# Will this change to a Trainium2 kernel pass its check?

The kernel runs 3 model parts in a row (ast, sdxl, stablelm) on the 8 cores of one Trainium2 chip. It is written with Tile and Bass and kept as a source tree under src/, which a build step joins into one file. The check builds it, runs it in the instruction-level simulator with the race detector on, and compares the outputs with a reference. The source before the change passes.

## The change

~~~diff
--- a/src/common/section.py
+++ b/src/common/section.py
@@ -52,6 +52,8 @@
         self.count[engine] += 1
         return Token(engine, self.count[engine])
     def do(self, engine, call, *args, needs=(), **kwargs):
+        if engine == "pool" and self.count[engine]:
+            needs = (*needs, Token(engine, self.count[engine]))
         self.need(engine, *needs)
         self.touch(engine, (*args, *kwargs.values()))
         return self.mark(engine, call(*args, **kwargs))
--- a/src/stablelm/attention.py
+++ b/src/stablelm/attention.py
@@ -1,15 +1,12 @@
-from src.common import heads
+from src.common.banks import Banks
 from src.common.gathered import Gathered
-from src.common.heads import SCALE
-from src.common.matmul import Wide, accumulate
 from src.common.norm import normalize, turn
-from src.common.project import weights_first
-from src.common.shapes import ACT, ALU, AXIS, CORES, F32, HEAD, PART, SHARD, blocks
-from src.common.softmax import exponential, masked, mix, negated_max, to_row
-from src.stablelm import config as cfg, rotary
+from src.common.section import Section
+from src.common.shapes import CORES, HEAD, PART, SHARD
+from src.stablelm import config as cfg
+from src.stablelm.causal import Heads
 from src.stablelm.plan import EARLIEST, MEETINGS, ROWS
-SPAN = -(-cfg.TOKENS // cfg.SENT)
-CUTS = blocks(cfg.TOKENS, 2 * cfg.SENT)
+from src.stablelm.project import BLOCKS, Projection
 def norm(env, cols):
     x, before = env.tile("l.x"), env.tile("y1")
     width = before.shape[1]
@@ -19,57 +16,41 @@
     normalize(env, x[:], normed[:], cfg.EPS, env.tile("work1"))
     turn(env, normed[:], columns.mine, lambda k: cols.col("g_a", k), lambda k: cols.col("b_a", k), columns.half, slice(1, SHARD, 2))
     columns.send()
-def qkv(env, cols):
-    source, weight = Gathered(env, "l", cfg.COLS), env.tile("l.wqkv")
-    def product(columns):
-        out = weights_first(env, weight, columns, cfg.COLS, lambda k, _: source.tokens(k, slice(0, SPAN)), 1, SPAN * cfg.SENT)
-        return out.piece(0)[:, : cfg.TOKENS]
-    for j in range(2 * cfg.MINE // PART):
-        kind, first = ("k", 2 * j) if j < 2 else ("q", 2 * j - 4)
-        out = product(slice(j * PART, (j + 1) * PART))
-        dst = env.tile(kind)
-        def store(rows, straight, crossed):
-            slot = first + rows.start // HEAD
-            env.nc.vector.tensor_tensor(out=dst[:HEAD, slot, : cfg.TOKENS], in0=straight, in1=crossed, op=ALU.add)
-        rotary.turn(env, out, cols.col(f"b_{kind}", j % 2), 1.0 if kind == "k" else SCALE, j, store)
-    for j in range(cfg.MINE // PART):
-        at = 2 * cfg.MINE + j * PART
-        value, vt = product(slice(at, at + PART)), env.tile(f"vt{j}")[:, : cfg.TOKENS]
-        env.nc.scalar.activation(vt, value, ACT.Identity, bias=cols.col("b_v", j))
-        heads.turn_values(env, vt, slice(2 * j, 2 * j + 2), CUTS)
-def attend(env):
-    for slot in range(cfg.HEADS):
-        out = env.tile(f"l.m{slot // 2}")[slot % 2 * HEAD : (slot % 2 + 1) * HEAD, :]
-        head(env, slot, out)
-    env.exchange.gather([(env.tile(f"l.mall{i}")[:], env.tile(f"l.m{i}")[:]) for i in range(cfg.MINE // PART)])
-def head(env, slot, out):
-    n, mask = cfg.TOKENS, env.tile("l.mask")
-    q, k, v = env.tile("q")[:, slot, :n], env.tile("k")[:, slot, :n], env.tile("v")
-    weights, rinv, neg = (env.tile(f"{name}{slot % 2}") for name in ("weights", "rinv", "neg"))
-    for b, (at, size) in enumerate(CUTS):
-        scores = Wide(env, size, 1, at + size)
-        masked(env, scores.piece(0), q[:, at : at + size], k[:, : at + size], at, mask[:size, 0, :size])
-        negated_max(env, neg[:size, b : b + 1], scores.piece(0), AXIS.X)
-    to_row(env, [neg[:size, b : b + 1] for b, (_, size) in enumerate(CUTS)], q[HEAD : HEAD + 1])
-    for b, (at, size) in enumerate(CUTS):
-        scores = Wide(env, size, 1, n - at)
-        masked(env, scores.piece(0), k[:, at : at + size], q[:, at:], 0, mask[:size, 1, :size])
-        exponential(env, weights[:size, b, at:n], scores.piece(0))
-    mix(env, out, rinv, [(v[:size, b, slot, :], weights[:size, b, at:n], at) for b, (at, size) in enumerate(CUTS)])
+def attend(env, cols):
+    mixed = [env.tile(f"l.m{j}") for j in range(BLOCKS)]
+    outs = [mixed[i // 2][i % 2 * HEAD : (i % 2 + 1) * HEAD, :] for i in range(cfg.HEADS)]
+    with Section(env, "l_attention") as s:
+        banks = Banks(env)
+        work = Projection(s, banks, cols, Gathered(env, "l", cfg.COLS))
+        work.products()
+        s.finish_all(work.last, env.tile("l.wqkv"), *work.source.every)
+        heads = Heads(s, banks, work.ready, outs)
+        heads.run()
+        for j, tile in enumerate(mixed):
+            s.finish(tile, heads.mixed[2 * j], heads.mixed[2 * j + 1])
+def send(env):
+    env.exchange.gather([(env.tile(f"l.mall{j}")[:], env.tile(f"l.m{j}")[:]) for j in range(BLOCKS)])
 def out(env):
     weight, before, odd = env.tile("l.wo"), env.tile("y1.all"), env.tile("l.odd")
-    column, waves = (env.pid * cfg.MINE) % before.shape[2], []
-    for b, (at, size) in enumerate(ROWS):
-        rows, y = env.arena.psum("one", [PART, 512], F32), env.tile(f"l.y{b}")
-        starts = [(r, EARLIEST + start) for block, r, start in MEETINGS if block == b]
-        pairs = [(odd[:, start : start + size], env.columns(before[:, r, :], column, cfg.MINE)) for r, start in starts]
-        pairs += [(env.tile(f"l.mall{i}")[:, r, at : at + size], weight[:, 2 * r + i, :]) for i in (0, 1) for r in range(CORES)]
-        accumulate(env, rows[:size, : cfg.MINE], pairs)
-        env.nc.vector.tensor_copy(y[:size, :], rows[:size, : cfg.MINE])
-        waves.append((env.tile(f"l.yall{b}")[:size], y[:size, :]))
-    env.exchange.gather(waves)
+    column = (env.pid * cfg.MINE) % before.shape[2]
+    with Section(env, "l_out") as s:
+        banks = Banks(env)
+        out = [banks.flat(b)[:size, : cfg.MINE] for b, (_, size) in enumerate(ROWS)]
+        for b, (_, size) in enumerate(ROWS):
+            starts = [(r, EARLIEST + start) for block, r, start in MEETINGS if block == b]
+            s.accumulate(out[b], [(odd[:, start : start + size], env.columns(before[:, r, :], column, cfg.MINE)) for r, start in starts], stop=False, mark=False)
+        for j in range(BLOCKS):
+            for b, (at, size) in enumerate(ROWS):
+                last = j == BLOCKS - 1
+                pairs = [(env.tile(f"l.mall{j}")[:, r, at : at + size], weight[:, 2 * r + j, :]) for r in range(CORES)]
+                made = s.accumulate(out[b], pairs, start=False, stop=last, mark=last)
+                if last:
+                    y = env.tile(f"l.y{b}")
+                    s.finish(y, s.do("dve", env.nc.vector.tensor_copy, y[:size, :], out[b], needs=(made,)))
 def end(env):
+    env.exchange.gather([(env.tile(f"l.yall{b}")[:size], env.tile(f"l.y{b}")[:size]) for b, (_, size) in enumerate(ROWS)])
     for b, (at, size) in enumerate(ROWS):
         every = env.tile(f"l.yall{b}")
         env.nc.sync.dma_start(out=env.outs[2][at : at + size, :].rearrange("p (r c) -> p r c", r=CORES), in_=every[:size])
+assert PART == 2 * HEAD
 
--- /dev/null
+++ b/src/stablelm/causal.py
@@ -0,0 +1,80 @@
+from src.common.shapes import ACT, ALU, AXIS, HEAD, PART
+from src.stablelm import config as cfg
+from src.stablelm.plan import ROWS
+N = cfg.TOKENS
+LATE = 256
+class Heads:
+    def __init__(self, s, banks, ready, outs):
+        self.s, self.env, self.banks, self.ready, self.outs = s, s.env, banks, ready, outs
+        self.mask, self.ident = s.env.tile("l.mask"), s.env.tile("ident")
+        self.least, self.row, self.weighed, self.summed, self.mixed = {}, {}, {}, {}, {}
+    def work(self, name, i):
+        return self.env.tile(f"{name}{i % 2}")
+    def masked(self, out, lhs, rhs, at, kind, needs):
+        size = out.shape[0]
+        self.s.matmul(out, lhs, rhs, True, False, needs)
+        return self.s.matmul(out[:, at : at + size], self.ident[:size, :size], self.mask[:size, kind, :size], False, True, mark=True)
+    def score(self, i, b):
+        s, (at, size), bank = self.s, ROWS[b], b % 2
+        out = self.banks.flat(bank)[:size, : at + size]
+        q, k = self.env.tile("q")[:, i, at : at + size], self.env.tile("k")[:, i, : at + size]
+        made = self.masked(out, q, k, at, 0, (self.ready["q", i], self.ready["k", i], *self.banks.needs(bank)))
+        neg = self.work("neg", i)[:size, b : b + 1]
+        self.least[i] = s.do("dve", self.env.nc.vector.tensor_reduce, out=neg, in_=out, axis=AXIS.X, op=ALU.max, negate=True, needs=(made,))
+        self.banks.release(bank, 1, self.least[i])
+    def turn(self, i):
+        s, bank = self.s, 6 + i % 2
+        row, needs = self.banks.flat(bank)[:1, :N], (self.least[i], *self.banks.needs(bank))
+        for b, (at, size) in enumerate(ROWS):
+            turned = s.matmul(row[:, at : at + size], self.work("neg", i)[:size, b : b + 1], self.ident[:size, :size], needs=needs, mark=b == len(ROWS) - 1)
+        self.row[i] = s.do("act", self.env.nc.scalar.copy, self.env.tile("q")[HEAD : HEAD + 1, i, :N], row, needs=(turned,))
+        self.banks.release(bank, 1, self.row[i])
+    def place(self, i, b):
+        first = 2 + i % 2 * 2
+        return (first, 0) if b == 0 else (first + 1, (b - 1) * LATE)
+    def weigh(self, i):
+        s, weights, outs, made = self.s, self.work("weights", i), [], []
+        for b, (at, size) in enumerate(ROWS):
+            bank, column = self.place(i, b)
+            outs.append(self.banks.flat(bank)[:size, column : column + N - at])
+            needs = (self.row[i], *(self.banks.needs(bank) if column == 0 else ()))
+            made.append(self.masked(outs[b], self.env.tile("k")[:, i, at : at + size], self.env.tile("q")[:, i, at:N], 0, 1, needs))
+        for b, (at, size) in enumerate(ROWS):
+            needs = (made[0] if b == 0 else made[-1], self.summed.get(i - 2))
+            token = s.do("act", self.env.nc.scalar.activation, weights[:size, b, at:N], outs[b], ACT.Exp, needs=needs)
+            self.weighed[i, b] = token
+        for b in range(len(ROWS)):
+            self.banks.release(self.place(i, b)[0], 1, token)
+    def sum(self, i):
+        s, weights, bank = self.s, self.work("weights", i), 6 + i % 2
+        for b, (at, size) in enumerate(ROWS):
+            needs = (self.weighed[i, b], self.ready["v", i // 2], *(self.banks.needs(bank) if b == 0 else ()))
+            last = b == len(ROWS) - 1
+            self.summed[i] = s.matmul(self.banks.flat(bank)[:, at:N], self.env.tile("v")[:size, b, i, :], weights[:size, b, at:N], b == 0, last, needs, last)
+    def divide(self, i):
+        s, nc, rinv, sums = self.s, self.env.nc, self.work("rinv", i)[:, :N], self.banks.flat(6 + i % 2)
+        log = s.do("act", nc.scalar.activation, rinv, sums[HEAD:, :N], ACT.Ln, needs=(self.summed[i], self.mixed.get(i - 2)))
+        inverse = s.do("act", nc.scalar.activation, rinv, rinv, ACT.Exp, scale=-1.0, needs=(log,))
+        self.mixed[i] = s.do("dve", nc.vector.tensor_tensor, out=self.outs[i], in0=sums[:HEAD, :N], in1=rinv, op=ALU.mult, needs=(inverse,))
+        self.banks.release(6 + i % 2, 1, self.mixed[i], inverse)
+    def ahead(self, i, *blocks):
+        if i < len(self.outs):
+            for b in blocks:
+                self.score(i, b)
+    def follow(self, i):
+        self.ahead(i + 1, 0)
+        self.turn(i)
+        self.ahead(i + 1, 1)
+    def run(self):
+        self.ahead(0, 0, 1, 2)
+        self.follow(0)
+        for i in range(len(self.outs)):
+            self.weigh(i)
+            if i:
+                self.divide(i - 1)
+            self.ahead(i + 1, 2)
+            self.sum(i)
+            if i + 1 < len(self.outs):
+                self.follow(i + 1)
+        self.divide(len(self.outs) - 1)
+
--- a/src/stablelm/layer.py
+++ b/src/stablelm/layer.py
@@ -5,10 +5,10 @@
     cols = weights.Vectors(env)
     return {
         "l.vectors": lambda: (rotary.load(env), cols.load()),
-        "l.tables": lambda: rotary.tables(env),
+        "l.tables": lambda: rotary.tables(env, cols),
         "l.norm": lambda: attention.norm(env, cols),
-        "l.qkv": lambda: attention.qkv(env, cols),
-        "l.attn": lambda: attention.attend(env),
+        "l.qkv": lambda: attention.attend(env, cols),
+        "l.attn": lambda: attention.send(env),
         "l.out": lambda: attention.out(env),
         "l.end": lambda: attention.end(env),
     }
--- a/src/stablelm/plan.py
+++ b/src/stablelm/plan.py
@@ -15,7 +15,7 @@
         Buffer("l.masks", [PART, 2, PART], F32, "l.vectors", "l.tables"),
         Buffer("l.pick", [cfg.TURNED // 2, PART], BF16, "l.tables", "l.tables"),
         Buffer("l.rotate", [PART, PART], BF16, "l.tables", "l.qkv"),
-        Buffer("l.mask", [PART, 2, PART], BF16, "l.tables", "l.attn"),
+        Buffer("l.mask", [PART, 2, PART], BF16, "l.tables", "l.qkv"),
         Buffer("l.odd.raw", [SHARD, WINDOW + PART], F32, "l.vectors", "l.tables"),
         Buffer("l.odd", [SHARD, WINDOW + PART], BF16, "l.tables", "l.out"),
         Buffer("l.cos", [PART, cfg.TOKENS], F32, "l.tables", "l.qkv"),
@@ -30,9 +30,10 @@
         *gathered.buffers("l", cfg.COLS, cfg.SENT, "l.norm", "l.qkv"),
         Buffer("l.wqkv", [PART, cfg.COLS, 3 * cfg.MINE], BF16, "s.up", "l.qkv"),
         Buffer("l.wo", [PART, cfg.COLS, cfg.MINE], BF16, "s.up", "l.out"),
-        *(Buffer(f"l.flat{i}", [PART, cfg.TOKENS], BF16, "l.qkv", "l.qkv") for i in (0, 1)),
-        *(Buffer(f"l.{n}{i}", [PART, cfg.TOKENS], F32, "l.qkv", "l.qkv") for i in (0, 1) for n in ("straight", "crossed")),
-        *(Buffer(f"l.m{i}", [PART, cfg.TOKENS], BF16, "l.attn", "l.out") for i in range(cfg.MINE // PART)),
+        *(Buffer(f"l.flat{i}", [PART, cfg.TOKENS], BF16, "l.qkv", "l.qkv") for i in range(4)),
+        *(Buffer(f"l.{n}{i}", [PART, cfg.TOKENS], F32, "l.qkv", "l.qkv") for i in range(4) for n in ("straight", "crossed")),
+        Buffer("l.qbias", [PART, 2], F32, "l.tables", "l.qkv"),
+        *(Buffer(f"l.m{i}", [PART, cfg.TOKENS], BF16, "l.qkv", "l.out") for i in range(cfg.MINE // PART)),
         *(Buffer(f"l.mall{i}", [PART, CORES, cfg.TOKENS], BF16, "l.attn", "l.out") for i in range(cfg.MINE // PART)),
         *(Buffer(f"l.y{b}", [PART, cfg.MINE], BF16, "l.out", "l.end") for b, _ in enumerate(ROWS)),
         *(Buffer(f"l.yall{b}", [PART, CORES, cfg.MINE], BF16, "l.out", "l.end") for b, _ in enumerate(ROWS)),
--- /dev/null
+++ b/src/stablelm/project.py
@@ -0,0 +1,51 @@
+from src.common.heads import SCALE
+from src.common.shapes import ACT, ALU, HEAD, PART
+from src.stablelm import config as cfg
+from src.stablelm.plan import ROWS
+SPAN = -(-cfg.TOKENS // cfg.SENT)
+WIDE = SPAN * cfg.SENT
+BLOCKS = cfg.MINE // PART
+ORDER = (("k", 0), ("q", 0), ("k", 1), ("q", 1), ("v", 0), ("v", 1))
+class Projection:
+    def __init__(self, s, banks, cols, source):
+        self.s, self.env, self.banks, self.cols, self.source = s, s.env, banks, cols, source
+        self.ready = {}
+    def products(self):
+        weight, depth = self.env.tile("l.wqkv"), cfg.COLS
+        for part in (range(depth // 2), range(depth // 2, depth)):
+            for bank, (kind, j) in enumerate(ORDER):
+                at = "kqv".index(kind) * cfg.MINE + j * PART
+                pairs = [(weight[:, k, at : at + PART], self.source.tokens(k, slice(0, SPAN))) for k in part]
+                end = part.stop == depth
+                made = self.s.accumulate(self.banks.flat(bank)[:, :WIDE], pairs, (), part.start == 0, end, end)
+                if end:
+                    self.last = made
+                    (self.values if kind == "v" else self.rotate)(kind, j, bank, made)
+    def rotate(self, kind, j, bank, made):
+        s, env, nc, n = self.s, self.env, self.env.nc, cfg.TOKENS
+        flat, straight, crossed = (env.tile(f"l.{name}{bank}") for name in ("flat", "straight", "crossed"))
+        bias, scale = (self.cols.col("b_k", j), 1.0) if kind == "k" else (env.tile("l.qbias")[:, j : j + 1], SCALE)
+        out = s.do("act", nc.scalar.activation, flat[:], self.banks.flat(bank)[:, :n], ACT.Identity, bias=bias, scale=scale, needs=(made,))
+        self.banks.release(bank, 1, out)
+        other = 6 + bank % 2
+        swapped = s.matmul(self.banks.flat(other)[:, :n], env.tile("l.rotate")[:], flat[:], needs=(out, *self.banks.needs(other)), mark=True)
+        cross = s.do("dve", nc.vector.tensor_tensor, out=crossed[:], in0=self.banks.flat(other)[:, :n], in1=env.tile("l.sin")[:], op=ALU.mult, needs=(swapped,))
+        self.banks.release(other, 1, cross)
+        along = s.do("pool", nc.gpsimd.tensor_tensor, out=straight[:], in0=flat[:], in1=env.tile("l.cos")[:], op=ALU.mult, needs=(out,))
+        for i, (engine, queue) in enumerate((("dve", nc.vector), ("pool", nc.gpsimd))):
+            rows, slot = slice(i * HEAD, (i + 1) * HEAD), 2 * j + i
+            token = s.do(engine, queue.tensor_tensor, out=env.tile(kind)[:HEAD, slot, :n], in0=straight[rows, :], in1=crossed[rows, :], op=ALU.add, needs=(along, cross))
+            self.ready[kind, slot] = token
+    def values(self, kind, j, bank, made):
+        s, env, nc, n = self.s, self.env, self.env.nc, cfg.TOKENS
+        vt, out = env.tile(f"vt{j}")[:, :n], self.banks.flat(bank)[:, : len(ROWS) * PART].rearrange("p (b c) -> p b c", c=PART)
+        flat = s.do("act", nc.scalar.activation, vt, self.banks.flat(bank)[:, :n], ACT.Identity, bias=self.cols.col("b_v", j), needs=(made,))
+        for b, (at, size) in enumerate(ROWS):
+            turned = s.matmul(out[:size, b, :], vt[:, at : at + size], env.tile("ident")[:], needs=(flat,), mark=b == len(ROWS) - 1)
+        whole = cfg.TOKENS // PART
+        for size, part in ((PART, slice(0, whole)), (cfg.TOKENS % PART, slice(whole, whole + 1))):
+            dst = env.tile("v")[:size, part, 2 * j : 2 * j + 2, :HEAD]
+            token = s.do("act", nc.scalar.copy, dst, out[:size, part, :].rearrange("p b (n e) -> p b n e", e=HEAD), needs=(turned,))
+        self.ready["v", j] = token
+        self.banks.release(bank, 1, token)
+
--- a/src/stablelm/rotary.py
+++ b/src/stablelm/rotary.py
@@ -1,5 +1,6 @@
 import numpy as np
 from src.common.consts import NEVER
+from src.common.heads import SCALE
 from src.common.shapes import ALU, BF16, F32, HEAD, PART, SHARD, blocks
 from src.stablelm import config as cfg
 from src.stablelm.plan import EARLIEST, WINDOW
@@ -26,8 +27,9 @@
     for i, name in enumerate(("cos", "sin")):
         for b, (at, size) in enumerate(blocks(cfg.TOKENS, PART)):
             nc.sync.dma_start(out=env.tile("l.angles")[:size, i, b, :], in_=env.ins[f"stablelm_{name}"][at : at + size, :])
-def tables(env):
+def tables(env, cols):
     nc, angles, turned, raw = env.nc, env.tile("l.angles"), env.tile("l.turned"), env.tile("l.raw")
+    nc.vector.tensor_scalar_mul(env.tile("l.qbias")[:], env.tile("l.cols")[:, cols.at["b_q"] : cols.at["b_q"] + 2], SCALE)
     nc.vector.tensor_copy(env.tile("l.odd")[:], env.tile("l.odd.raw")[:])
     nc.vector.tensor_copy(env.tile("l.mask")[:], env.tile("l.masks")[:])
     nc.vector.tensor_copy(env.tile("l.rotate")[:], raw[:, :PART])
@@ -41,14 +43,4 @@
         nc.tensor.matmul(spread[:, : cfg.TOKENS], lhsT=env.tile("l.pick")[:], rhs=turned[:, i, :], start=True, stop=True)
         rest = raw[:, 2 * PART + i : 2 * PART + i + 1]
         nc.vector.tensor_scalar(out=env.tile(f"l.{name}")[:], in0=spread[:, : cfg.TOKENS], scalar1=rest, scalar2=None, op0=ALU.add)
-def turn(env, psum, bias, scale, turnno, store):
-    nc = env.nc
-    flat, straight, crossed = (env.tile(f"l.{n}{turnno % 2}") for n in ("flat", "straight", "crossed"))
-    nc.vector.tensor_scalar(out=flat[:], in0=psum, scalar1=bias, scalar2=scale, op0=ALU.add, op1=ALU.mult)
-    swapped = env.arena.psum("one", [PART, 512], F32)
-    nc.tensor.matmul(swapped[:, : cfg.TOKENS], lhsT=env.tile("l.rotate")[:], rhs=flat[:], start=True, stop=True)
-    nc.vector.tensor_tensor(out=crossed[:], in0=swapped[:, : cfg.TOKENS], in1=env.tile("l.sin")[:], op=ALU.mult)
-    nc.gpsimd.tensor_tensor(out=straight[:], in0=flat[:], in1=env.tile("l.cos")[:], op=ALU.mult)
-    for rows in (slice(0, HEAD), slice(HEAD, PART)):
-        store(rows, straight[rows, :], crossed[rows, :])
 
~~~

## Review

Nothing has been printed yet beyond the change itself, which rewrites stablelm attention around Section and Banks. Which files make up src/, and where do section.py and banks.py lie?

~~~text
$ wc -l src/*
    1 src/NAME
   49 src/ast/attention.py
   20 src/ast/config.py
   26 src/ast/layer.py
   35 src/ast/mlp.py
   39 src/ast/plan.py
   46 src/ast/weights.py
  206 src/build.py
   52 src/common/arena.py
   19 src/common/banks.py
   25 src/common/columns.py
   22 src/common/consts.py
   14 src/common/env.py
   18 src/common/exchange.py
   27 src/common/gathered.py
   41 src/common/heads.py
   20 src/common/matmul.py
   62 src/common/mlp.py
   30 src/common/norm.py
   28 src/common/products.py
   14 src/common/project.py
   33 src/common/qkv.py
   68 src/common/section.py
   18 src/common/shapes.py
   19 src/common/shares.py
   32 src/common/softmax.py
   18 src/common/stream.py
   99 src/common/units.py
   40 src/main.py
   20 src/schedule.py
   56 src/sdxl/attention.py
   18 src/sdxl/config.py
   83 src/sdxl/cross.py
   34 src/sdxl/layer.py
   29 src/sdxl/memory.py
   36 src/sdxl/mlp.py
   57 src/sdxl/plan.py
   36 src/sdxl/weights.py
   74 src/stablelm/attention.py
   14 src/stablelm/config.py
   14 src/stablelm/layer.py
   39 src/stablelm/plan.py
   53 src/stablelm/rotary.py
   19 src/stablelm/weights.py
 1703 total
~~~

The listing showed section.py with 68 lines and banks.py with 19 lines, both in src/common. How does Section order an instruction with its needs, count its semaphores and end?

~~~text
$ cat -n src/common/section.py | sed -n '1,68p'
1	ENGINES = ("pe", "act", "dve", "pool")
2	class Token:
3	    def __init__(self, engine, value):
4	        self.engine, self.value = engine, value
5	class Semaphores:
6	    def __init__(self, env, sets=2):
7	        self.sets = [{e: env.tc.alloc_semaphore(f"section{i}_{e}") for e in ENGINES} for i in range(sets)]
8	        self.turn = 0
9	    def take(self):
10	        self.turn += 1
11	        return self.sets[self.turn % len(self.sets)]
12	class Section:
13	    def __init__(self, env, name):
14	        self.env, self.name, self.sems = env, name, env.semaphores.take()
15	        nc = env.nc
16	        self.queues = {"pe": nc.tensor, "act": nc.scalar, "dve": nc.vector, "pool": nc.gpsimd}
17	        self.count, self.seen, self.early = dict.fromkeys(ENGINES, 0), {}, {}
18	        self.used = {e: {} for e in ENGINES}
19	        self.unmarked = False
20	    def __enter__(self):
21	        self.done = {}
22	        self.body = self.env.tc.tile_critical(name=self.name, done=self.done)
23	        self.body.__enter__()
24	        return self
25	    def __exit__(self, *error):
26	        assert error[0] or not self.unmarked, f"{self.name}: the last matmul does not count"
27	        for engine in ENGINES:
28	            tiles = [t for name, t in self.used[engine].items() if name not in self.early]
29	            if self.count[engine]:
30	                self.done.setdefault((self.sems[engine], self.count[engine]), []).extend(t[:] for t in tiles)
31	        for tile, tokens in self.early.values():
32	            for token in tokens:
33	                self.done.setdefault((self.sems[token.engine], token.value), []).append(tile[:])
34	        return self.body.__exit__(*error)
35	    def finish(self, tile, *tokens):
36	        self.early[tile[:].tensor.name] = (tile, tokens)
37	    def finish_all(self, token, *tiles):
38	        for tile in tiles:
39	            self.finish(tile, token)
40	    def need(self, engine, *tokens):
41	        for token in tokens:
42	            if token is not None and self.seen.get((engine, token.engine), 0) < token.value:
43	                self.queues[engine].wait_ge(self.sems[token.engine], token.value)
44	                self.seen[engine, token.engine] = token.value
45	    def touch(self, engine, aps):
46	        for ap in aps:
47	            name = getattr(getattr(ap, "tensor", None), "name", None)
48	            if name in self.env.arena.by_tensor:
49	                self.used[engine][name] = self.env.arena.by_tensor[name]
50	    def mark(self, engine, instruction):
51	        instruction.then_inc(self.sems[engine], 1)
52	        self.count[engine] += 1
53	        return Token(engine, self.count[engine])
54	    def do(self, engine, call, *args, needs=(), **kwargs):
55	        self.need(engine, *needs)
56	        self.touch(engine, (*args, *kwargs.values()))
57	        return self.mark(engine, call(*args, **kwargs))
58	    def matmul(self, out, lhs, rhs, start=True, stop=True, needs=(), mark=False):
59	        self.need("pe", *needs)
60	        self.touch("pe", (out, lhs, rhs))
61	        instruction = self.env.nc.tensor.matmul(out, lhsT=lhs, rhs=rhs, start=start, stop=stop)
62	        self.unmarked = not mark
63	        return self.mark("pe", instruction) if mark else None
64	    def accumulate(self, out, pairs, needs=(), start=True, stop=True, mark=True):
65	        last, token = len(pairs) - 1, None
66	        for i, (lhs, rhs) in enumerate(pairs):
67	            token = self.matmul(out, lhs, rhs, start and i == 0, stop and i == last, needs if i == 0 else (), mark and i == last)
68	        return token
~~~

Section waits on per-engine counts, keeps a seen table, and passes a done map of semaphore counts to tile_critical; no clear stands in it. What do Banks.flat, needs and release do, and with how many banks?

~~~text
$ cat -n src/common/banks.py | sed -n '1,19p'
1	from src.common.shapes import F32, PART
2	TILES = ((0, 2), (2, 2), (4, 2), (6, 2))
3	COLUMNS = 512
4	class Banks:
5	    def __init__(self, env):
6	        self.tiles = [(first, count, env.arena.banks(first, [PART, count, COLUMNS], F32)) for first, count in TILES]
7	        self.free = [()] * 8
8	    def view(self, bank, count=1):
9	        for first, n, tile in self.tiles:
10	            if first <= bank and bank + count <= first + n:
11	                return tile[:, bank - first : bank - first + count, :]
12	        raise AssertionError((bank, count))
13	    def flat(self, bank):
14	        return self.view(bank)[:, 0, :]
15	    def needs(self, bank, count=1):
16	        return [token for i in range(bank, bank + count) for token in self.free[i]]
17	    def release(self, bank, count, *tokens):
18	        for i in range(bank, bank + count):
19	            self.free[i] = tokens
~~~

Banks keeps only the last release tokens of a bank. What are the lifetimes and shapes of the stablelm buffers in plan.py as it stands before the change?

~~~text
$ cat -n src/stablelm/plan.py | sed -n '1,39p'
1	from src.common import columns, gathered
2	from src.common.arena import Buffer
3	from src.common.shapes import BF16, CORES, F32, PART, SHARD, blocks
4	from src.stablelm import config as cfg
5	COLUMNS = 2 * cfg.COLS + 6
6	ROWS = blocks(cfg.TOKENS, PART)
7	MEETINGS = [(b, r, at - cfg.SENT * r) for b, (at, size) in enumerate(ROWS) for r in range(CORES) if -size < at - cfg.SENT * r < cfg.SENT]
8	EARLIEST = -min(start for _, _, start in MEETINGS)
9	WINDOW = EARLIEST + max(start for _, _, start in MEETINGS)
10	def tables():
11	    return [
12	        Buffer("l.angles", [PART, 2, len(ROWS), cfg.TURNED // 2], BF16, "l.vectors", "l.tables"),
13	        Buffer("l.turned", [cfg.TURNED // 2, 2, cfg.TOKENS], BF16, "l.tables", "l.tables"),
14	        Buffer("l.raw", [PART, 2 * PART + 2], F32, "l.vectors", "l.tables"),
15	        Buffer("l.masks", [PART, 2, PART], F32, "l.vectors", "l.tables"),
16	        Buffer("l.pick", [cfg.TURNED // 2, PART], BF16, "l.tables", "l.tables"),
17	        Buffer("l.rotate", [PART, PART], BF16, "l.tables", "l.qkv"),
18	        Buffer("l.mask", [PART, 2, PART], BF16, "l.tables", "l.attn"),
19	        Buffer("l.odd.raw", [SHARD, WINDOW + PART], F32, "l.vectors", "l.tables"),
20	        Buffer("l.odd", [SHARD, WINDOW + PART], BF16, "l.tables", "l.out"),
21	        Buffer("l.cos", [PART, cfg.TOKENS], F32, "l.tables", "l.qkv"),
22	        Buffer("l.sin", [PART, cfg.TOKENS], F32, "l.tables", "l.qkv"),
23	    ]
24	def buffers():
25	    return [
26	        *columns.buffers("l", COLUMNS, "l.vectors", "l.vectors", "l.qkv"),
27	        *tables(),
28	        Buffer("l.x", [SHARD, cfg.WIDTH], F32, "l.norm", "l.norm"),
29	        Buffer("l.n", [SHARD, cfg.WIDTH], BF16, "l.norm", "l.norm"),
30	        *gathered.buffers("l", cfg.COLS, cfg.SENT, "l.norm", "l.qkv"),
31	        Buffer("l.wqkv", [PART, cfg.COLS, 3 * cfg.MINE], BF16, "s.up", "l.qkv"),
32	        Buffer("l.wo", [PART, cfg.COLS, cfg.MINE], BF16, "s.up", "l.out"),
33	        *(Buffer(f"l.flat{i}", [PART, cfg.TOKENS], BF16, "l.qkv", "l.qkv") for i in (0, 1)),
34	        *(Buffer(f"l.{n}{i}", [PART, cfg.TOKENS], F32, "l.qkv", "l.qkv") for i in (0, 1) for n in ("straight", "crossed")),
35	        *(Buffer(f"l.m{i}", [PART, cfg.TOKENS], BF16, "l.attn", "l.out") for i in range(cfg.MINE // PART)),
36	        *(Buffer(f"l.mall{i}", [PART, CORES, cfg.TOKENS], BF16, "l.attn", "l.out") for i in range(cfg.MINE // PART)),
37	        *(Buffer(f"l.y{b}", [PART, cfg.MINE], BF16, "l.out", "l.end") for b, _ in enumerate(ROWS)),
38	        *(Buffer(f"l.yall{b}", [PART, CORES, cfg.MINE], BF16, "l.out", "l.end") for b, _ in enumerate(ROWS)),
39	    ]
~~~

Open hazards include the two semaphore sets reused by two new sections, SBUF space, and the bank tokens. Where do the docs define tile_critical?

~~~text
$ grep -rnE 'tile_critical|done=|done:' docs
(library or docs, not printed)
~~~

The grep pointed to docs/trainium-docs/programming-models/02-tile.md lines 118 to 160 for critical sections. What orders engines within a section, and what must done cover?

~~~text
$ cat -n docs/trainium-docs/programming-models/02-tile.md | sed -n '116,172p'
(library or docs, not printed)
~~~

The page showed that Tile puts no waits of its own between the instructions of a body, even on one engine, and that it counts a semaphore listed in done across the sections of a context, holding an increment back until the count of the section before is reached, so the two reused sets are kept apart by it. What shapes and types do the weights, neg and rinv tiles have in units.py?

~~~text
$ cat -n src/common/units.py | sed -n '1,60p'
1	from src.common.arena import Buffer
2	from src.common.heads import HALF, UNIT
3	from src.common.shapes import ACT, ALU, AXIS, BF16, F32, HEAD, PART, TOKENS
4	BUFS = 2
5	BLOCKS, CUTS = TOKENS // PART, UNIT // PART
6	def buffers(first, last):
7	    return [
8	        b
9	        for i in range(BUFS)
10	        for b in (
11	            Buffer(f"weights{i}", [PART, BLOCKS, UNIT], BF16, first, last),
12	            Buffer(f"rinv{i}", [HEAD, UNIT], F32, first, last),
13	            Buffer(f"peaks{i}", [PART, CUTS, 2], F32, first, last),
14	            Buffer(f"neg{i}", [PART, 8], BF16, first, last),
15	        )
16	    ]
17	class Unit:
18	    def __init__(self, unit, slot, out, ready_q, ready_k, ready_v):
19	        self.unit, self.slot, self.out, self.ready_q, self.ready_k, self.ready_v = unit, slot, out, ready_q, ready_k, ready_v
20	class Attention:
21	    def __init__(self, s, banks, units):
22	        self.s, self.env, self.banks, self.units = s, s.env, banks, units
23	        self.row, self.weighed, self.summed, self.mixed = {}, {}, {}, {}
24	    def work(self, name, i):
25	        return self.env.tile(f"{name}{i % BUFS}")
26	    def score(self, i, t):
27	        s, u, half, bank = self.s, self.units[i], TOKENS // 2, t % 2
28	        (b, h), out = divmod(t, 2), self.banks.flat(bank)[:, :half]
29	        q, k = self.env.tile("q")[:, u.unit, b * PART : (b + 1) * PART], self.env.tile("k")[:, u.slot, h * half : (h + 1) * half]
30	        made = s.matmul(out, q, k, needs=(*u.ready_q, *u.ready_k, *self.banks.needs(bank)), mark=True)
31	        self.peak = s.do("dve", self.env.nc.vector.tensor_reduce, out=self.work("peaks", i)[:, b, h : h + 1], in_=out, axis=AXIS.X, op=ALU.max, needs=(made,))
32	        self.banks.release(bank, 1, self.peak)
33	    def combine(self, i):
34	        out, peaks = self.work("neg", i)[:, :CUTS], self.work("peaks", i)[:]
35	        self.least = self.s.do("dve", self.env.nc.vector.tensor_reduce, out=out, in_=peaks, axis=AXIS.X, op=ALU.max, negate=True, needs=(self.peak,))
36	    def turn(self, i):
37	        s, env, bank = self.s, self.env, 6 + i % 2
38	        neg, row = self.work("neg", i), self.banks.flat(bank)[:1, :UNIT]
39	        needs = (self.least, *self.banks.needs(bank))
40	        for b in range(CUTS):
41	            turned = s.matmul(row[:, b * PART : (b + 1) * PART], neg[:, b : b + 1], env.tile("ident")[:], needs=needs, mark=b == CUTS - 1)
42	        self.row[i] = s.do("act", env.nc.scalar.copy, env.tile("q")[HEAD : HEAD + 1, self.units[i].unit, :], row, needs=(turned,))
43	        self.banks.release(bank, 1, self.row[i])
44	    def weigh(self, i, j):
45	        s, u, bank = self.s, self.units[i], 2 + j % 2 * 2
46	        out, k = self.banks.view(bank, 2)[:, :, :UNIT], self.env.tile("k")[:, u.slot, :]
47	        for n in (0, 1):
48	            at = (2 * j + n) * PART
49	            made = s.matmul(out[:, n, :], k[:, at : at + PART], self.env.tile("q")[:, u.unit, :], needs=(self.row[i], *self.banks.needs(bank, 2)), mark=n == 1)
50	        token = s.do("act", self.env.nc.scalar.activation, self.work("weights", i)[:, 2 * j : 2 * j + 2, :], out, ACT.Exp, needs=(made, self.summed.get(i - BUFS)))
51	        self.weighed[i, j] = token
52	        self.banks.release(bank, 2, token)
53	    def sum(self, i, j):
54	        s, u, bank = self.s, self.units[i], 6 + i % 2
55	        out, v, weights = self.banks.flat(bank)[:, :UNIT], self.env.tile("v"), self.work("weights", i)
56	        pairs = [(v[:, b, u.slot, :], weights[:, b, :]) for b in (2 * j, 2 * j + 1)]
57	        needs = (self.weighed[i, j], *u.ready_v, *(self.banks.needs(bank) if j == 0 else ()))
58	        self.summed[i] = s.accumulate(out, pairs, needs, j == 0, 2 * j + 2 == BLOCKS, 2 * j + 2 == BLOCKS)
59	    def invert(self, i):
60	        s, rinv, sums = self.s, self.work("rinv", i), self.banks.flat(6 + i % 2)
~~~

units.py showed neg as BF16, rinv as HEAD rows of F32 and two buffers each, which the modulo 2 in causal.py matches. What are TOKENS, SENT, COLS and MINE in stablelm/config.py?

~~~text
$ cat -n src/stablelm/config.py | sed -n '1,14p'
1	from src.common.shapes import CORES, HEAD, PART
2	WIDTH = 2048
3	COLS = WIDTH // PART
4	TOKENS = 320
5	SENT = 48
6	HEADS = 32 // CORES
7	MINE = HEADS * HEAD
8	TURNED = 16
9	EPS = "eps6"
10	ALL = ("core_a", "core_b", "hbm")
11	SHARDING = {
12	    **{f"stablelm_w_{n}": (None, ALL) for n in ("q", "k", "v", "o")},
13	    **{f"stablelm_b_{n}": (ALL,) for n in ("q", "k", "v")},
14	}
~~~

TOKENS is 320, so ROWS holds 128, 128 and 64 rows, and the late scores take columns 0 to 191 and 256 to 319 of one bank, inside its 512. Completion order on one engine is still open. Where do the docs say that an instruction starts before its predecessor on the same engine has written, and whether its increment comes in order?

~~~text
$ grep -rnE '([Bb]ack-to-back|[Cc]onsecutive|earlier|previous) instruction.*(write|finish|complet|drain)|semaphore race|increments? .*(in order|order of)|deep pipeline|overlap.*(RAW|WAR|WAW)' docs
(library or docs, not printed)
~~~

The grep pointed to docs/trainium-docs/programming-models/01-bass.md line 203, which speaks of waits on one engine. Which rules stand around that line, and do they cover an instruction on GpSimd, ACT or DVE that counts on one semaphore?

~~~text
$ cat -n docs/trainium-docs/programming-models/01-bass.md | sed -n '172,236p'
(library or docs, not printed)
~~~

Rule 5 at line 204 of 01-bass.md asks for a semaphore wait where a Pool instruction reads, through SBUF, what another GpSimd core wrote in the Pool instruction before it, and the new self-wait in Section.do gives one; rule 6 does not fire, since the DVE add has both inputs at partition 0. May a GpSimd tensor_tensor read partitions 64 to 127 and write 0 to 63?

~~~text
$ grep -rnE 'shift|start partition|different partition|out.*partition.*(differ|same)|[Ss]emaphore|in order' docs/trainium-docs/engines/04-gpsimd-engine.md
(library or docs, not printed)
~~~

Lines 134 and 143 of 04-gpsimd-engine.md tie completion to a semaphore wait; they did not say whether a partition offset between input and output is allowed on GpSimd. What gap do those lines describe between GpSimd cores, and does a wait on the engine's own semaphore close it?

~~~text
$ cat -n docs/trainium-docs/engines/04-gpsimd-engine.md | sed -n '118,160p'
(library or docs, not printed)
~~~

Lines 133 to 145 of 04-gpsimd-engine.md showed that a wait on the completion semaphore of the writing Pool instruction orders a later Pool read behind another GpSimd core's write, and Section.do now adds that wait before each later Pool instruction of a section. Does the changed kernel run clean in the check?

## Verdict

1. The change moves stablelm attention and its output product into two Sections, where waits on tokens stand in for the waits that Tile does not add between the instructions of a body (02-tile.md line 118).
2. GpSimd order: straight is written and read back by Pool. The add needs along and cross, and Section.do makes Pool wait for its previous count, so a Pool count implies the earlier ones. Closed.
3. Banks: turn and sum share banks 6 and 7. row[i] guards sum(i); cross or mixed(i-2) with inverse guards turn(i). At their first use by Heads, banks 0 to 5 wait for ACT tokens of the projection; after that, banks 0 and 1 wait for the latest reduce that read the bank, and banks 2 to 5 for the last Exp of the head that used them before. With 320 tokens, late scores use columns 0-191 and 256-319. Closed.
4. Two-buffer tiles: the reduce into neg waits for a matmul behind turn(i-2) on PE, weights for summed(i-2), rinv for mixed(i-2). The write to q's row HEAD waits for turned, behind that head's scores. Closed.
5. Semaphores: two sets alternate, and for a semaphore listed in done, Tile adds the entry count to the body's waits and holds an increment until the previous section's count is reached (02-tile.md line 157). In-section waits name earlier tokens, so no cycle arises there.
6. Lifetimes: l.mask, l.qbias and l.m cover their uses in the diff.
7. Open: the SBUF total was not computed, GpSimd's partition offset has no printed rule, and ACT and DVE completion order was not printed. Each likely holds. The kernel likely passes.

Forecast: passes.

## The check

~~~text
tile_stack_ast_sdxl_stablelm.py: 44 modules, 1647 lines
Relative error of output 0 in the simulator: 3.859e-03
Relative error of output 1 in the simulator: 4.687e-03
Relative error of output 2 in the simulator: 4.704e-03
1 passed
~~~

## What the pass rests on

The check passed with relative errors of 3.859e-03, 4.687e-03 and 4.704e-03, so this run ended without a race report; which wait carries that is not shown by a pass. The wait of Heads.weigh on row[i] is not backed by the bank tokens of the diff. Does the race detector report the q tile when this wait alone is gone?

In causal.py, Heads.turn lets ACT copy the negated maxima into row HEAD of q, and Heads.weigh lets PE read the q slot with that row. The token row[i] is the wait between them. For head 0, weigh asks for banks 2 and 3, whose needs name ACT instructions of the projection, which come before the copy; between the copy and weigh only score(1, 1) is traced, whose bank need is a DVE token for bank 1. Without row[i], PE can read the row before or during the ACT write, so the race detector should stop the run.

~~~diff
--- a/src/stablelm/causal.py
+++ b/src/stablelm/causal.py
@@ -37,7 +37,7 @@
         for b, (at, size) in enumerate(ROWS):
             bank, column = self.place(i, b)
             outs.append(self.banks.flat(bank)[:size, column : column + N - at])
-            needs = (self.row[i], *(self.banks.needs(bank) if column == 0 else ()))
+            needs = tuple(self.banks.needs(bank)) if column == 0 else ()
             made.append(self.masked(outs[b], self.env.tile("k")[:, i, at : at + size], self.env.tile("q")[:, i, at:N], 0, 1, needs))
         for b, (at, size) in enumerate(ROWS):
             needs = (made[0] if b == 0 else made[-1], self.summed.get(i - 2))
~~~

Data race: the build should succeed, and the simulator's race detector should raise RaceCondition on the q tile, between the ACT copy into row HEAD and a PE matmul of Heads.weigh that reads it.

~~~text
tile_stack_ast_sdxl_stablelm.py: 44 modules, 1647 lines
E   concourse.bass_interp.WorkerRaceCondition: Worker process crashed during simulation: 1 (exit code 1), 2 (exit code 1), 3 (exit code 1), 4 (exit code 1), 5 (exit code 1), 6 (exit code 1), 7 (exit code 1), 8 (exit code 1)
E   Worker 1 raised bass_rust.RaceCondition: Single-core race (core 0)
E   WRITE(q_112) without proper synchronization with prior op READ(q_112) which is PE instruction #2355, but this WRITE is only synchronized with PE instructions through #2352.
E   Prior Instruction I-3263 :  PE Matmult out=[dt.float32@bank2_3044_set:[[1024, 128], [1, 320]]] in=[dt.bfloat16@q_112_set:[[1920, 128], [1, 320]], dt.bfloat16@k_107_set:[[3072, 128], [1, 128]]] start_tensor_calc=True stop_tensor_calc=False tile_size=(128, 128) tile_position=(0, 0)  layer=timed_kernel/l.qkv
E   Current Instruction I-3258 : ACT TensorCopy wait:S[Activation_88]>=52 out=[dt.bfloat16@q_112_set+122880:[[1920, 1], [1, 320]]] in=[dt.float32@bank6_3046_set:[[1024, 1], [1, 320]]]  update:S[section1_act]++1 layer=timed_kernel/l.qkv
E   Prior READ AP: PhysicalAccessPattern(ap=[[1920, 128], [1, 320]], offset=0, dtype=dt.bfloat16, dynamic_ap_info=None, memref='q_112', memsetref='q_112_set', shape_register=None, bass_ap=None)
E   Current WRITE AP: PhysicalAccessPattern(ap=[[1920, 1], [1, 320]], offset=122880, dtype=dt.bfloat16, dynamic_ap_info=None, memref='q_112', memsetref='q_112_set', shape_register=None, bass_ap=None)
E   Shadow view of prior READ:2557
E   Shadow view of current WRITE:2560
E   Prior Instruction Traceback:
E     File "test_sim_stack_ast_sdxl_stablelm.py", line 1161, in test_tile_stack_ast_sdxl_stablelm
E       _rtest()
E     File "test_sim_stack_ast_sdxl_stablelm.py", line 867, in test_tile_stack_ast_sdxl_stablelm
E       _ret = tile_stack_ast_sdxl_stablelm_kernel(tc, ins, outs)
E     File "src/main.py:40, in tile_stack_ast_sdxl_stablelm_kernel
E       schedule__run(env, LAYERS)
E     File "src/schedule.py:18, in schedule__run
E       work[stage]()
E     File "src/stablelm/layer.py:10, in <lambda>
E       "l.qkv": lambda: stablelm_attention__attend(env, cols),
E     File "src/stablelm/attention.py:28, in stablelm_attention__attend
E       heads.run()
E     File "src/stablelm/causal.py:72, in run
E       self.weigh(i)
E     File "src/stablelm/causal.py:41, in weigh
E       made.append(self.masked(outs[b], self.env.tile("k")[:, i, at : at + size], self.env.tile("q")[:, i, at:stablelm_causal__N], 0, 1, needs))
E     File "src/stablelm/causal.py:15, in masked
E       self.s.matmul(out, lhs, rhs, True, False, needs)
E     File "src/common/section.py:63, in matmul
E       instruction = self.env.nc.tensor.matmul(out, lhsT=lhs, rhs=rhs, start=start, stop=stop)
E   Current Instruction Traceback:
E     File "test_sim_stack_ast_sdxl_stablelm.py", line 1161, in test_tile_stack_ast_sdxl_stablelm
E       _rtest()
E     File "test_sim_stack_ast_sdxl_stablelm.py", line 867, in test_tile_stack_ast_sdxl_stablelm
E       _ret = tile_stack_ast_sdxl_stablelm_kernel(tc, ins, outs)
E     File "src/main.py:40, in tile_stack_ast_sdxl_stablelm_kernel
E       schedule__run(env, LAYERS)
E     File "src/schedule.py:18, in schedule__run
E       work[stage]()
E     File "src/stablelm/layer.py:10, in <lambda>
...
E     File "src/common/section.py:59, in do
E       return self.mark(engine, call(*args, **kwargs))
E   caused by RuntimeError: in instruction I-3258: OpDebugInfo(OpDebugInfoData { op_name: None, tensorizer_id: None, filename: Some("tile_stack_ast_sdxl_stablelm.py"), lineno: Some(134), bass_funcname: Some("common_section__Section.do"), kernel_name: Some("test_tile_stack_ast_sdxl_stablelm:timed_kernel/l.qkv"), 
E   (The other workers' errors are in this exception's `raised`, and on stderr.)
1 failed
~~~

## Why

In src/stablelm/causal.py, Heads.turn has ACT copy the negated maxima into row HEAD of tile q, and Heads.weigh makes PE wait for that copy's token row[i] before its matmuls read q. With this wait the check passed. With row[i] alone removed, the race detector raised RaceCondition on q: the ACT write was synchronized with PE only through #2352, while the matmul of weigh that had read q was #2355. So the tokens left in weigh did not order that pair. The runs do not isolate the other waits, among them the Pool self-wait in Section.do, nor the reuse of the semaphore sets.

In src/common/units.py and in the passing causal.py, weigh gives row[i] to its matmuls that read q; in causal.py the bank tokens without row[i] left q racing.

Read before the verdict: src/common/section.py:1-68, src/common/banks.py:1-19, src/stablelm/plan.py:1-39, docs/trainium-docs/programming-models/02-tile.md:116-172, src/common/units.py:1-60, src/stablelm/config.py:1-14, docs/trainium-docs/programming-models/01-bass.md:172-236, docs/trainium-docs/engines/04-gpsimd-engine.md:118-160.
